# Will this change to a Trainium2 kernel pass its check?

The kernel runs 3 model parts in a row (pythia, gemma, granited) on the 8 cores of one Trainium2 chip. It is written with Tile and Bass and kept as a source tree under src/, which a build step joins into one file. The check builds it, runs it in the instruction-level simulator with the race detector on, and compares the outputs with a reference. The source before the change passes.

## The change

~~~diff
--- /dev/null
+++ b/src/gemma/gated.py
@@ -0,0 +1,39 @@
+from src.common.env import ACT, ALU, BF16, P
+from src.gemma import config as c
+from src.gemma import plan
+from src.gemma.mlp import TILES
+BANKS = 2
+def semaphores(env):
+    return {name: env.tc.alloc_semaphore(f"gated_{name}") for name in ("pe", "act", "dve")}
+def run(env, half, s):
+    nc, a, gm = env.nc, env.arena, env.state["gm"]
+    sems = gm.setdefault("gated", None) or semaphores(env)
+    gm["gated"] = sems
+    pe, act, dve = sems["pe"], sems["act"], sems["dve"]
+    names = [f"gemma_w_gate{s}", f"gemma_w_up{s}"]
+    weights = [env.stream.get(name) for name in names]
+    h2, hid = gm["h2"][half], gm["hid", half]
+    toks = h2[:].rearrange("f r k (a p) -> f k a r p", a=2)
+    acc = [env.state["acc"].next("gm_gated", [P, 2, 256]) for _ in range(BANKS)]
+    g = [a.sb("gm_gelu", [P, 256], BF16, plan.GELU_AT[n]) for n in range(BANKS)]
+    read = [h2[:], *(page[0][:] for w in weights for page in w.pages)]
+    done = {(pe, 2 * TILES): read, (act, TILES): [], (dve, TILES): [hid[:], *(t[:] for t in acc + g)]}
+    with env.tc.tile_critical(name=f"gated{half}{s}", done=done):
+        for m in range(TILES):
+            bank, gate = acc[m % BANKS], g[m % BANKS]
+            if m >= BANKS:
+                nc.tensor.wait_ge(dve, m - BANKS + 1)
+            for j, w in enumerate(weights):
+                for k in range(c.KT):
+                    last = nc.tensor.matmul(bank[:, j], lhsT=w.at(k, slice(m * P, m * P + P)), rhs=toks[:, k], start=k == 0, stop=k == c.KT - 1)
+                last.then_inc(pe, 1)
+            if m >= BANKS:
+                nc.scalar.wait_ge(dve, m - BANKS + 1)
+            nc.scalar.wait_ge(pe, 2 * m + 1)
+            nc.scalar.activation(out=gate[:], in_=bank[:, 0], func=ACT.Gelu_apprx_tanh).then_inc(act, 1)
+            nc.vector.wait_ge(act, m + 1)
+            nc.vector.wait_ge(pe, 2 * m + 2)
+            nc.vector.tensor_tensor(out=hid[:, TILES * s + m, :], in0=bank[:, 1], in1=gate[:], op=ALU.mult).then_inc(dve, 1)
+    if half:
+        env.stream.done(*names)
+
--- a/src/gemma/sequence.py
+++ b/src/gemma/sequence.py
@@ -5,7 +5,7 @@
 from src.gemma import config as c
 from src.gemma import mlp as products
 from src.gemma import owner as rows
-from src.gemma import plan, qkv
+from src.gemma import gated, plan, qkv
 from src.granited import attention as gr_attention
 from src.granited import plan as gr_plan
 from src.granited import residual as gr_residual
@@ -62,11 +62,13 @@
     stream.pump(after=st["mark"])
     for p in publish:
         p.store()
-    finish(second, products.gate_up(env, 1, 1))
+    finish(second)
+    gated.run(env, 1, 1)
     st["ex"].close()
     gr_residual.open_entry(env)
     gr_tables.build(env)
-    finish(products.gate_up(env, 0, 2), products.gate_up(env, 1, 2))
+    gated.run(env, 0, 2)
+    gated.run(env, 1, 2)
     stream.give(plan.GELU_AT[0], arena.G)
 def down(env):
     st, stream = env.state, env.stream
~~~

## Review

The change replaces three gate_up generators of src/gemma/sequence.py with one hand-synchronised critical section in src/gemma/gated.py. How does the old gate_up in src/gemma/mlp.py order its matmuls, place its GELU tiles, and finish a stream page?

~~~text
$ cat -n src/gemma/mlp.py | sed -n '1,80p'
1	from src.common import arena
2	from src.common.env import ACT, ALU, BF16, P
3	from src.common.pages import Load, rows_of
4	from src.gemma import config as c
5	from src.common.products import accumulate
6	from src.common.evac import copy
7	from src.gemma import plan
8	CHUNK = 384
9	TILES = CHUNK // P
10	def o_loads(env):
11	    return [Load("gemma_o", 2, 1, c.D, rows_of(env.ins["gemma_w_o"].rearrange("(k p) n -> p k n", p=P)), run=c.RUN)]
12	def mlp_loads(env):
13	    def cols(name, s, k, n):
14	        src = env.ins[name][:, s * n : (s + 1) * n].rearrange("(k p) n -> p k n", p=P)
15	        return Load(f"{name}{s}", k, k // 3, n, rows_of(src), run=c.RUN if n > CHUNK else 0)
16	    pairs = [cols(name, s, c.KT, CHUNK) for s in range(c.FF // CHUNK) for name in ("gemma_w_gate", "gemma_w_up")]
17	    return pairs + [cols("gemma_w_down", s, c.FF // P, 2 * CHUNK) for s in range(c.D // CHUNK // 2)]
18	def loads(env):
19	    return o_loads(env) + mlp_loads(env)
20	def rows_out(env, half, name, kt, lhs, rhs, done=lambda s: None):
21	    st = env.state
22	    part = st["gm"][f"part{half}"] = env.arena.sb(f"{name}{half}", [P, 2, c.D], BF16, plan.PART_AT[name][half])
23	    for s in range(c.D // CHUNK):
24	        for a in range(2):
25	            toks = slice(P * a, P * a + P)
26	            acc = st["acc"].next(name, [P, CHUNK])
27	            env.state["mark"] = accumulate(env, acc[:], ((lhs(k, toks), rhs(k, s)) for k in range(kt)))
28	            copy(env, a, part[:, a, s * CHUNK : (s + 1) * CHUNK], acc[:])
29	        if half:
30	            done(s)
31	        yield
32	def attention_out(env, half):
33	    mixt, w = env.state["gm"]["mixt"][:, :, 256 * half : 256 * half + 256], env.stream.get("gemma_o")
34	    yield from rows_out(env, half, "gm_part", 2, lambda k, toks: mixt[:, k, toks], lambda k, s: w.at(k, slice(s * CHUNK, (s + 1) * CHUNK)))
35	    if half:
36	        env.stream.done("gemma_o")
37	def gate_up(env, half, s):
38	    st, a = env.state, env.arena
39	    gm = st["gm"]
40	    if s == 0:
41	        gm["hid", half] = a.sb(f"gm_hid{half}", [P, c.FF // P, 256], BF16, plan.HID_AT[half])
42	    toks = gm["h2"][half][:].rearrange("f r k (a p) -> f k a r p", a=2)
43	    names = [f"gemma_w_gate{s}", f"gemma_w_up{s}"]
44	    for m in range(TILES):
45	        acc = st["acc"].next("gm_gu", [P, 2, 256])
46	        for j, name in enumerate(names):
47	            w = env.stream.get(name)
48	            env.state["mark"] = accumulate(env, acc[:, j], ((w.at(k, slice(m * P, m * P + P)), toks[:, k]) for k in range(c.KT)))
49	            if j == 0:
50	                yield
51	        out = gm["hid", half][:, TILES * s + m, :]
52	        gelu(env, out, acc[:, 0], acc[:, 1], m % 2)
53	        yield
54	    if half:
55	        env.stream.done(*names)
56	def gelu(env, out, gate, up, turn):
57	    g = env.arena.sb("gm_gelu", [P, 256], BF16, plan.GELU_AT[turn])
58	    env.nc.scalar.activation(out=g[:], in_=gate, func=ACT.Gelu_apprx_tanh)
59	    env.nc.vector.tensor_tensor(out=out, in0=up, in1=g[:], op=ALU.mult)
60	def down(env, half):
61	    hid, get = env.state["gm"]["hid", half], env.stream.get
62	    def done(s):
63	        if s % 2:
64	            env.stream.done(f"gemma_w_down{s // 2}")
65	    def rhs(k, s):
66	        return get(f"gemma_w_down{s // 2}").at(k, slice((s % 2) * CHUNK, (s % 2 + 1) * CHUNK))
67	    yield from rows_out(env, half, "gm_down", c.FF // P, lambda k, toks: hid[:, k, toks], rhs, done)
~~~

mlp.py lines 44 to 53 show each matmul group going through accumulate with mark updated. Nothing printed yet tells how critical sections are documented. Which pages under docs/ describe critical sections?

~~~text
$ grep -rnE critical docs
(library or docs, not printed)
~~~

The grep in docs/ points to 02-tile.md, from line 118 on, for critical sections. What does a body with done guarantee at its entry, for its semaphores and for its readers and writers?

~~~text
$ cat -n docs/trainium-docs/programming-models/02-tile.md | sed -n '114,176p'
(library or docs, not printed)
~~~

02-tile.md says that with done= Tile orders a body instruction behind what came before the section on its operands, and shifts each wait_ge on a listed semaphore by the value that semaphore had reached when the section began, while order inside the body belongs to the kernel. Hazards so far: (a) acc banks reused or half-read, (b) GELU and page bytes rewritten, (c) counts shared by three sections, (d) engine order. For hazard (b), how does arena.sb in src/common/arena.py place a tile?

~~~text
$ cat -n src/common/arena.py | sed -n '1,80p'
1	from src.common.env import BF16, F32
2	BANK = 2048
3	KB = 1024
4	CONSTS = {"common": (0, 4 * KB), "pythia": (4 * KB, 9 * KB), "gemma": (9 * KB, 14 * KB), "granited": (4 * KB, 9 * KB)}
5	ACT0 = 14 * KB
6	X = ACT0
7	NT = X + 24 * KB
8	HA = NT + 20 * KB
9	G = HA + 20 * KB
10	RECV = G + 18 * KB
11	RING = RECV + 10 * KB
12	G2 = 173 * KB
13	RING_END = G2
14	END = G2 + 18 * KB
15	class Arena:
16	    def __init__(self, tc, stack):
17	        self.sbuf = stack.enter_context(tc.sbuf_pool(name="arena", bufs=1))
18	        self.psum = stack.enter_context(tc.psum_pool(name="banks", bufs=1))
19	        self.top = {layer: start for layer, (start, _) in CONSTS.items()}
20	    def sb(self, name, shape, dtype, at):
21	        return self.sbuf.tile(list(shape), dtype, name=name, tag=f"{name}@{at}", offset=at)
22	    def bank(self, name, bank, shape, dtype=F32):
23	        return self.psum.tile(list(shape), dtype, name=name, tag=f"{name}@{bank}", offset=bank * BANK)
24	    def const(self, layer, name, shape, dtype):
25	        at = self.top[layer]
26	        self.top[layer] = at + bytes_of(shape, dtype)
27	        assert self.top[layer] <= CONSTS[layer][1], (name, self.top[layer])
28	        return self.sb(f"{layer}_{name}", shape, dtype, at)
29	def bytes_of(shape, dtype):
30	    size = 2 if dtype == BF16 else 4
31	    for n in shape[1:]:
32	        size *= n
33	    return (size + 31) // 32 * 32
~~~

For hazard (a), the acc object was only seen as state with a next method. Which lines of src/ build it, define next, and take tiles from it or from PSUM otherwise?

~~~text
$ grep -rnE '"acc"\]|def next|class .*:|space=|psum|PSUM' src
src/pythia/mlp.py:17:        acc = st["acc"].next("up_acc", [P, c.T])
src/pythia/mlp.py:54:            acc = st["acc"].next("out_acc", [P, n])
src/pythia/qkv.py:46:    banks = [st["acc"], st["acc"]] if half == 0 else [st["att"], st["acc"]]
src/gemma/mlp.py:26:            acc = st["acc"].next(name, [P, CHUNK])
src/gemma/mlp.py:45:        acc = st["acc"].next("gm_gu", [P, 2, 256])
src/gemma/qkv.py:18:    acc = env.state["acc"].next("gm_qkv", [P, 2, 256])
src/common/pages.py:3:class Load:
src/common/pages.py:10:class Weight:
src/common/rank0.py:13:class Publish:
src/common/arena.py:15:class Arena:
src/common/arena.py:18:        self.psum = stack.enter_context(tc.psum_pool(name="banks", bufs=1))
src/common/arena.py:23:        return self.psum.tile(list(shape), dtype, name=name, tag=f"{name}@{bank}", offset=bank * BANK)
src/common/banks.py:6:class Banks:
src/common/banks.py:9:    def next(self, name, shape, dtype=F32):
src/common/stream.py:6:class Stream:
src/common/consts.py:4:class Consts:
src/common/env.py:13:class Env:
src/common/exchange.py:2:class Round:
src/build.py:43:class Module:
src/granited/tables.py:7:class Small:
src/granited/mlp.py:6:    acc = env.state["acc"].next(name, [P, c.OWN, c.B])
src/granited/mlp.py:24:    acc = [env.state["acc"].next(f"gr_{name}", [P, n, c.B]) for name in ("gate", "up")]
src/granited/attention.py:24:    acc = env.state["acc"].next("gr_qkv", [P, 3, c.B])
src/granited/attention.py:50:    acc, bd = env.state["acc"], st["bd"]
src/granited/residual.py:8:class Feats:
src/granited/residual.py:28:class LayerRound(exchange.Round):
~~~

arena.py lines 20 to 23 give every tile a pool tag and a fixed offset, and the grep shows acc users as well as src/common/banks.py line 6 as its class; how Tile orders two tags at one offset is not yet shown. Which banks does next rotate over, and how many?

~~~text
$ cat -n src/common/banks.py | sed -n '1,30p'
1	from src.common.env import F32
2	ALL = dict(acc=[0, 1, 2, 3], tp=[4, 5], att=[6, 7])
3	NARROW = dict(acc=[0, 1], own=[2, 3])
4	def use(env, plan):
5	    env.state.update({name: Banks(env.arena, banks) for name, banks in plan.items()})
6	class Banks:
7	    def __init__(self, arena, banks):
8	        self.arena, self.banks, self.turn = arena, banks, 0
9	    def next(self, name, shape, dtype=F32):
10	        bank = self.banks[self.turn % len(self.banks)]
11	        self.turn += 1
12	        return self.arena.bank(name, bank, shape, dtype)
~~~

Which lines of 02-tile.md speak of offset=, overlapping tiles, bank conflicts or release?

~~~text
$ grep -rnE 'offset=|[Bb]ank|released|deadlock' docs/trainium-docs/programming-models/02-tile.md
(library or docs, not printed)
~~~

In gated.py PE writes both halves of one bank and ACT reads the first, released by PE's count 2m+1, which covers the gate group alone. Which docs lines say what happens when PE writes a PSUM bank that another engine reads, or when start=True meets a bank?

~~~text
$ grep -rnE 'same (PSUM )?bank|bank (collision|conflict)|PSUM bank.*(read|writ)|start=True|zero region' docs/trainium-docs
(library or docs, not printed)
~~~

02-tile.md line 303 says Tile serialises accesses to the same bank within one tensor, unless both are matmuls or PE transposes, and between the instructions of a body it adds no waits (line 118); banks.py rotates at most four banks. In gated.py ACT reads bank[:, 0] once pe reaches 2m+1, while PE may write bank[:, 1]. Do lines 166 to 220 of 02-psum.md say that the simulator reports this?

~~~text
$ cat -n docs/trainium-docs/memories/02-psum.md | sed -n '164,222p'
(library or docs, not printed)
~~~

Whether the race detector itself exempts any same-bank access was not printed yet. Which lib/ lines name a PSUM collision or bank check in the simulator?

~~~text
$ grep -rnE '[Pp][Ss][Uu][Mm][_ ].*([Cc]olli|COLLI)|bank collision|psum_race|PSUM_COLLISION' lib/concourse
(library or docs, not printed)
~~~

02-psum.md line 206 says the detector raises PsumBankConflict when two engines use the same bank and quadrant with no order between them, even on different bytes. The grep in lib/ points to race_detector.pyi line 48. Does it exempt any pair of PE write and ACT read?

~~~text
$ cat -n lib/concourse/race_detector.pyi | sed -n '20,99p'
(library or docs, not printed)
~~~

race_detector.pyi lines 44 to 49 exempt no PE write against an ACT read, bytes aside; banks.py lines 2 to 3 leave at most four acc banks. The check decides whether the conflict in gated.py fires.

## Verdict

1. The change moves three gate_up calls into done= sections, where 02-tile.md line 118 says Tile adds no waits between the body's instructions.
2. Before, acc [P, 2, 256] in F32 filled one 2048-byte bank (banks.py line 9, arena.py line 23), mlp.py traced both groups before gelu, and Tile put accesses to the same bank within one tensor in order, unless both were matmuls or PE transposes (02-tile.md line 303).
3. Now PE increments pe after the gate group and goes straight on to the up group, writing bank[:, 1]. ACT waits for 2m+1, the gate count, and reads bank[:, 0]. The up group reaches 2m+2, which DVE alone awaits in the body. PE does not wait for act before the up group. The write and the read share bank and quadrants with no order; 02-psum.md line 206 and race_detector.pyi lines 44 to 49 make this PsumBankConflict whatever the bytes. It fires likely at m=0.
4. Reuse at m=2 is closed: PE and ACT wait for dve 1, and DVE waited for act and pe first.
5. Counts are closed: 2*3=6, 3 and 3 match the done keys, and Tile offsets them per section.
6. Bytes: the pages and h2 are listed under pe, the GELU tiles, acc and hid under dve.
7. Engine order is open in part: the drains that an unlisted tensor would keep were not examined; a hang there is weighed as unlikely. The bank conflict weighs most.

Forecast: data race.

## The check

~~~text
tile_stack_pythia_gemma_granited.py: 43 modules, 1668 lines
E   concourse.bass_interp.WorkerRaceCondition: Worker process crashed during simulation: 1 (exit code 1), 2 (exit code 1), 3 (exit code 1), 4 (exit code 1), 5 (exit code 1), 6 (exit code 1), 7 (exit code 1), 8 (exit code 1)
E   Worker 1 raised bass_rust.PsumBankConflict: PSUM bank conflict (core 0): Activation READ(gm_gated_4129) and the earlier PE WRITE(gm_gated_4129) both use PSUM bank 3, partitions 0-31, and nothing orders them: the earlier instruction is PE instruction #3697 and engine Activation is only synchronized with PE instructions through #3694. Two engines may not access one 2048-byte PSUM bank within the same 32-partition quadrant at the same time, reads included and whether or not their bytes overlap (here partitions 0-127 on PE and 0-127 on Activation): the bank is one single-ported RAM per partition and the hardware does not arbitrate. On trn2 the NEFF runs to completion and NRT reports TRAINIUM_NC_ERROR_TYPE_PSUM_COLLISION (NRT_EXEC_COMPLETED_WITH_ERR, code 1004), a colliding read can return corrupted data and a colliding Activation or DVE write is mostly dropped; measured for every pairing of a PE write, an Activation read or write and a DVE read or write in one block, clean across quadrants and across banks. Order the two with a semaphore wait, or put them on different banks. (neuron-
E   Prior Instruction I-4155 :  PE Matmult out=[dt.float32@gm_gated_4129_set+256:[[512, 128], [1, 256]]] in=[dt.bfloat16@h21_2085_set+64:[[4608, 128], [16, 2], [576, 8], [1, 16]], dt.bfloat16@w_gemma_w_up1_0_2733_set+768:[[2304, 128], [1, 128]]] start_tensor_calc=False stop_tensor_calc=False tile_size=(128, 128) tile_position=(0, 0)  layer=timed_kernel
E   Current Instruction I-4172 : ACT Activation wait:S[DVE_88]>=385 out=[dt.bfloat16@gm_gelu_4131_set:[[256, 128], [1, 256]]] in=[dt.float32@gm_gated_4129_set:[[512, 128], [1, 256]], 0, 1, 0] func=ActivationFunctionType.Gelu_apprx_tanh  update:S[gated_act]++1 layer=timed_kernel
E   Prior WRITE AP: PhysicalAccessPattern(ap=[[512, 128], [1, 256]], offset=256, dtype=dt.float32, dynamic_ap_info=None, memref='gm_gated_4129', memsetref='gm_gated_4129_set', shape_register=None, bass_ap=None)
E   Current READ AP: PhysicalAccessPattern(ap=[[512, 128], [1, 256]], offset=0, dtype=dt.float32, dynamic_ap_info=None, memref='gm_gated_4129', memsetref='gm_gated_4129_set', shape_register=None, bass_ap=None)
E   Prior Instruction Traceback:
E     File "test_sim_stack_pythia_gemma_granited.py", line 1161, in test_tile_stack_pythia_gemma_granited
E       _rtest()
E     File "test_sim_stack_pythia_gemma_granited.py", line 867, in test_tile_stack_pythia_gemma_granited
E       _ret = tile_stack_pythia_gemma_granited_kernel(tc, ins, outs)
E     File "src/main.py:8, in tile_stack_pythia_gemma_granited_kernel
E       schedule__run(tc, ins, outs)
E     File "src/schedule.py:27, in schedule__run
E       gemma_sequence__mlp(env)
E     File "src/gemma/sequence.py:66, in gemma_sequence__mlp
E       gemma_gated__run(env, 1, 1)
E     File "src/gemma/gated.py:28, in gemma_gated__run
E       last = nc.tensor.matmul(bank[:, j], lhsT=w.at(k, slice(m * common_env__P, m * common_env__P + common_env__P)), rhs=toks[:, k], start=k == 0, stop=k == gemma_config__KT - 1)
E   Current Instruction Traceback:
E     File "test_sim_stack_pythia_gemma_granited.py", line 1161, in test_tile_stack_pythia_gemma_granited
E       _rtest()
E     File "test_sim_stack_pythia_gemma_granited.py", line 867, in test_tile_stack_pythia_gemma_granited
E       _ret = tile_stack_pythia_gemma_granited_kernel(tc, ins, outs)
E     File "src/main.py:8, in tile_stack_pythia_gemma_granited_kernel
E       schedule__run(tc, ins, outs)
E     File "src/schedule.py:27, in schedule__run
E       gemma_sequence__mlp(env)
E     File "src/gemma/sequence.py:66, in gemma_sequence__mlp
E       gemma_gated__run(env, 1, 1)
E     File "src/gemma/gated.py:33, in gemma_gated__run
E       nc.scalar.activation(out=gate[:], in_=bank[:, 0], func=common_env__ACT.Gelu_apprx_tanh).then_inc(act, 1)
E   (The other workers' errors are in this exception's `raised`, and on stderr.)
1 failed
~~~

## Finding the cause

The check confirms the data race: a PsumBankConflict in the first new section, between the up matmul at gated.py line 28 and the activation at line 33. The patch raises ACT's count from the gate group to the up group. Does the changed kernel then pass the whole check?

The message names PE I-4155, a matmul into gm_gated_4129 at element offset 256 (bank[:, 1], gemma_w_up1), and ACT I-4172, the Gelu read at offset 0 (bank[:, 0]), both in PSUM bank 3. ACT is synchronised with PE through #3694 while the write is #3697. In gated.py the gate group's last matmul adds 1 to pe, the up group starts at once, and nc.scalar.wait_ge(pe, 2 * m + 1) releases ACT with the gate group alone. Tile adds no wait between the instructions of a body, so the old same-bank order is lost. The line of the change that set it off is that wait: 2 * m + 2 is the count after both groups of tile m.

~~~diff
--- a/src/gemma/gated.py
+++ b/src/gemma/gated.py
@@ -29,7 +29,7 @@
                 last.then_inc(pe, 1)
             if m >= BANKS:
                 nc.scalar.wait_ge(dve, m - BANKS + 1)
-            nc.scalar.wait_ge(pe, 2 * m + 1)
+            nc.scalar.wait_ge(pe, 2 * m + 2)
             nc.scalar.activation(out=gate[:], in_=bank[:, 0], func=ACT.Gelu_apprx_tanh).then_inc(act, 1)
             nc.vector.wait_ge(act, m + 1)
             nc.vector.wait_ge(pe, 2 * m + 2)
~~~

The check should pass. ACT reads each bank after both matmul groups, DVE reads it after ACT, and PE reuses it after DVE. The two banks still let PE work on the next tile meanwhile. The risk left is likely a drain or order at the section edges that this run never reached.

~~~text
tile_stack_pythia_gemma_granited.py: 43 modules, 1668 lines
Relative error of output 0 in the simulator: 4.062e-03
Relative error of output 1 in the simulator: 6.366e-03
Relative error of output 2 in the simulator: 7.547e-03
1 passed
~~~

## Why

In src/gemma/gated.py each acc tile, named gm_gated, holds the gate product in bank[:, 0] and the up product in bank[:, 1] of one PSUM bank. ACT waited for pe at 2 * m + 1, the count after the gate group, while PE went on to the up group. The first run ended in PsumBankConflict: the Gelu read of gm_gated_4129 and a PE write at offset 256, both in bank 3, with nothing ordering them. Raising that wait to 2 * m + 2 was the one edit, and the next run passed, which isolates the count. In these gate and up products, the Gelu read held where it came behind both groups of its tile, as traced in src/gemma/mlp.py or by the count 2 * m + 2 in gated.py, and failed where the gate group alone released it.

Read before the verdict: src/gemma/mlp.py:1-80, docs/trainium-docs/programming-models/02-tile.md:114-176, src/common/arena.py:1-80, src/common/banks.py:1-30, docs/trainium-docs/memories/02-psum.md:164-222, lib/concourse/race_detector.pyi:20-99.
